# Will this change to a Trainium2 kernel pass its check?

The kernel runs 3 model parts in a row (vitl, musicgen, llama1b) on the 8 cores of one Trainium2 chip. It is written with Tile and Bass and kept as a source tree under src/, which a build step joins into one file. The check builds it, runs it in the instruction-level simulator with the race detector on, and compares the outputs with a reference. The source before the change passes.

## The change

~~~diff
--- a/src/llama1b/combine.py
+++ b/src/llama1b/combine.py
@@ -2,15 +2,13 @@
 from src.common.order import whole
 from src.common.vectors import vec
 from src.llama1b.config import L
-def run(k, tiles):
-    nc, (scaled, added) = k.nc, k.s_heads[2:]
-    weights = {name: k.stream.w[L + name] for name, _ in tiles}
-    pieces = {id(p): p for name, kt in tiles for p in (weights[name].piece(kt), weights[name].piece(KT + kt))}
-    done = {(scaled, len(tiles)): whole(k.cols[1]), (added, len(tiles)): whole(k.cols[1], *pieces.values())}
+def run(k, name):
+    nc, (scaled, added), w = k.nc, k.s_heads[2:], k.stream.w[L + name]
+    done = {(scaled, KT): whole(k.cols[1]), (added, KT): whole(k.cols[1], *w.pieces)}
     with k.tc.tile_critical(name="llama_combine", done=done):
-        for n, (name, kt) in enumerate(tiles):
-            first, second = weights[name].at(kt), weights[name].at(KT + kt)
+        for kt in range(KT):
+            first, second = w.at(kt), w.at(KT + kt)
             nc.scalar.activation(second, second, ACT.Identity, scale=vec(k, L + "g_m", KT + kt)).then_inc(scaled, 1)
-            nc.vector.wait_ge(scaled, n + 1)
+            nc.vector.wait_ge(scaled, kt + 1)
             nc.vector.scalar_tensor_tensor(first, first, vec(k, L + "g_m", kt), second, ALU.mult, ALU.add).then_inc(added, 1)
 
--- a/src/schedule.py
+++ b/src/schedule.py
@@ -60,9 +60,9 @@
     vitl.feed_forward_gains(k)
     vitl.output(k)
     consts.last(k)
-    musicgen.head_gains(k)
     vitl.feed_forward(k)
     source.run(k)
+    musicgen.head_gains(k)
     with vitl.opened_h(k) as cc:
         finish.run(k)
         vitl.gather_h(k, cc)
@@ -78,10 +78,9 @@
     cross.attend(k, [k.hi, k.lo])
     musicgen.cross_output(k)
     musicgen.feed_forward_gains(k)
-    tiles = [(name, kt) for name in ("w_gate", "w_up") for kt in range(8)]
-    combine.run(k, tiles[:12])
+    combine.run(k, "w_gate")
     musicgen.feed_forward(k)
-    combine.run(k, tiles[12:])
+    combine.run(k, "w_up")
     k.stream.load(weights.LLAMA_ROWS, (k.go, 8))
     k.stream.load(weights.LLAMA_GATE_UP, (k.go, 9))
 def llama_layer(k):
--- a/src/weights.py
+++ b/src/weights.py
@@ -5,13 +5,13 @@
 def named(layer, *entries):
     return tuple((layer + name, *rest) for name, *rest in entries)
 FIRST = named(VITL, *HEADS)
-START = named(VITL, OUT) + named(MUSICGEN, ("w_ck", 1), ("w_cv", 1)) + named(VITL, *FEED_FORWARD) + named(MUSICGEN, *HEADS)
-VITL_OUT = named(MUSICGEN, (*OUT, 0, 3))
-VITL_FEED_FORWARD = named(MUSICGEN, (*OUT, 3, 4), ("w_cq", 4))
-VITL_FINISH = named(MUSICGEN, ("w_co", 4, 0, 3))
-MUSICGEN_HEADS = named(MUSICGEN, ("w_co", 4, 3, 4), ("w_up", 2), ("w_down", 2, 0, 1))
-MUSICGEN_OUT = named(MUSICGEN, ("w_down", 2, 1, 2)) + named(LLAMA, ("w_gate", 8), ("w_up", 8, 0, 2), ("w_up", 8, 4, 6))
-MUSICGEN_FEED_FORWARD = named(LLAMA, ("w_up", 8, 2, 4), ("w_up", 8, 6, 8))
-LLAMA_ROWS = named(LLAMA, ("w_down", 8, 0, 4))
-LLAMA_GATE_UP = named(LLAMA, ("w_down", 8, 4, 8))
+START = named(VITL, OUT, *FEED_FORWARD)
+VITL_OUT = named(MUSICGEN, *HEADS, ("w_ck", 1), ("w_cv", 1))
+VITL_FEED_FORWARD = named(MUSICGEN, OUT, ("w_cq", 4, 0, 1))
+VITL_FINISH = named(MUSICGEN, ("w_cq", 4, 1, 4))
+MUSICGEN_HEADS = named(MUSICGEN, ("w_co", 4))
+MUSICGEN_OUT = named(MUSICGEN, ("w_up", 2), ("w_down", 2)) + named(LLAMA, ("w_gate", 8))
+MUSICGEN_FEED_FORWARD = named(LLAMA, ("w_up", 8))
+LLAMA_ROWS = named(LLAMA, ("w_down", 8, 0, 3))
+LLAMA_GATE_UP = named(LLAMA, ("w_down", 8, 3, 8))
 
~~~

## Review

The change moves weight loads between stages, moves musicgen.head_gains later and splits the combine step by tensor. Which files make up src, and where would the weight stream and its memory lie?

~~~text
$ wc -l src/*
    1 src/NAME
  206 src/build.py
   31 src/common/affine.py
   27 src/common/arena.py
   28 src/common/consts.py
    8 src/common/context.py
   16 src/common/dims.py
   12 src/common/exchange.py
   16 src/common/fold.py
   30 src/common/heads.py
   79 src/common/mlp.py
    2 src/common/order.py
   26 src/common/outproj.py
   17 src/common/rank0.py
   89 src/common/rownorm.py
   16 src/common/rows_out.py
  131 src/common/selfattn.py
   54 src/common/stream.py
   44 src/common/vectors.py
    7 src/common/warm.py
   15 src/llama1b/combine.py
    8 src/llama1b/config.py
   58 src/llama1b/down.py
   30 src/llama1b/gate_up.py
   14 src/llama1b/plan.py
   18 src/llama1b/residual.py
   48 src/llama1b/rows.py
   16 src/main.py
   41 src/musicgen/blocks.py
    1 src/musicgen/config.py
   93 src/musicgen/cross.py
   14 src/musicgen/plan.py
   32 src/musicgen/source.py
  101 src/schedule.py
   40 src/vitl/blocks.py
    1 src/vitl/config.py
   13 src/vitl/finish.py
   26 src/vitl/inputs.py
   65 src/vitl/norm_in.py
   12 src/vitl/plan.py
   16 src/weights.py
 1502 total
~~~

The listing shows src/common/stream.py with 54 lines and src/common/arena.py with 27 lines as the likely homes of the weight stream and its memory. How does the stream place, load and guard weight pieces?

~~~text
$ cat -n src/common/stream.py | sed -n '1,54p'
1	from src.common.arena import RING
2	from src.common.dims import P
3	from src.common.order import whole
4	SLOTS = 8
5	def k_rows(name, src):
6	    if name.endswith(("_w_ck", "_w_cv")):
7	        view = src.rearrange("(p a) n -> p a n", p=P)
8	        return lambda kt, n: view[:, kt : kt + n, :]
9	    if src.shape[0] == 1024 and name.endswith(("_w_q", "_w_k", "_w_v", "_w_cq", "_w_up")):
10	        view = src.rearrange("(b p i) n -> p b (i n)", b=4, i=2)
11	        return lambda kt, n: view[:, kt // 2 : (kt + n) // 2, :]
12	    view = src.rearrange("(a p) n -> p a n", p=P)
13	    return lambda kt, n: view[:, kt : kt + n, :]
14	class Weight:
15	    def __init__(self, step, cols):
16	        self.step, self.cols, self.by_index = step, cols, {}
17	    @property
18	    def pieces(self):
19	        return [self.by_index[i] for i in sorted(self.by_index)]
20	    def piece(self, kt):
21	        return self.by_index[kt // self.step]
22	    def at(self, kt):
23	        return self.piece(kt)[:, kt % self.step, :]
24	class Stream:
25	    def __init__(self, k):
26	        self.k, self.at, self.n, self.w = k, 0, 0, {}
27	        self.sem = k.sems("stream", " ".join(f"s{i}" for i in range(SLOTS)))
28	    def load(self, plan, hold=None):
29	        nc, done, count = self.k.nc, {}, [0] * SLOTS
30	        with self.k.tc.tile_critical(name="stream", done=done):
31	            if hold is not None:
32	                nc.sync.wait_ge(*hold)
33	            for name, pieces, *some in plan:
34	                src = self.k.ins[name]
35	                kts, cols = src.shape[0] // P, src.shape[1]
36	                step = kts // pieces
37	                rows = k_rows(name, src)
38	                w = self.w.setdefault(name, Weight(step, cols))
39	                for i in range(*some or (0, pieces)):
40	                    size = step * cols * 2
41	                    if self.at + size > RING:
42	                        self.at = 0
43	                    t = self.k.arena.place(f"{name}_{i}", [P, step, cols], offset=self.k.arena.ring + self.at)
44	                    self.at += size
45	                    s = self.n % SLOTS
46	                    if count[s]:
47	                        nc.sync.wait_ge(self.sem[s], 16 * count[s])
48	                    source = rows(i * step, step)
49	                    out = t[:] if tuple(source.shape) == tuple(t.shape) else t[:].rearrange("p (b i) n -> p b (i n)", i=2)
50	                    nc.sync.dma_start(out=out, in_=source).then_inc(self.sem[s], 16)
51	                    count[s] += 1
52	                    done[(self.sem[s], 16 * count[s])] = whole(t)
53	                    self.n += 1
54	                    w.by_index[i] = t
~~~

The listing named src/schedule.py with 101 lines, one of the three files that the change edits. In which order do the stages and the stream loads run before the change?

~~~text
$ cat -n src/schedule.py | sed -n '1,80p'
1	from src import weights
2	from src.common import affine, consts, heads, mlp, outproj, rownorm, rows_out, selfattn, vectors
3	from src.common.stream import Stream
4	from src.llama1b import combine, down, gate_up, residual
5	from src.llama1b import plan as llama_plan
6	from src.llama1b import rows as llama_rows
7	from src.musicgen import blocks as musicgen
8	from src.musicgen import cross
9	from src.musicgen import plan as musicgen_plan
10	from src.musicgen import source
11	from src.vitl import blocks as vitl
12	from src.vitl import finish, inputs, norm_in
13	from src.vitl import plan as vitl_plan
14	def place(k):
15	    k.col, k.cols, k.vec_rows = {}, [], []
16	    vitl_plan.place(k)
17	    rownorm.place(k)
18	    heads.place(k)
19	    selfattn.place(k)
20	    outproj.place(k)
21	    affine.place(k)
22	    mlp.place(k)
23	    finish.place(k)
24	    musicgen_plan.place(k)
25	    llama_plan.place(k)
26	    residual.place(k)
27	    rows_out.place(k)
28	    k.stream = Stream(k)
29	    k.go, k.s_pool = k.sems("stream", "go pool")
30	def run(k):
31	    place(k)
32	    with k.tc.manual_schedule():
33	        start(k)
34	        vitl_layer(k)
35	        musicgen_layer(k)
36	        llama_layer(k)
37	def start(k):
38	    load = k.stream.load
39	    consts.first(k)
40	    consts.rest(k)
41	    inputs.clear(k)
42	    pid = k.nc.gpsimd.partition_id()
43	    inputs.positions(k)
44	    load(weights.FIRST)
45	    vectors.load(k, vectors.FIRST, k.nc.scalar, k.stream.sem[7])
46	    load(weights.START[:1])
47	    vectors.load(k, vectors.REST, k.nc.sync, k.s_kept)
48	    inputs.rows(k, pid)
49	    residual.build(k, pid)
50	    load(weights.START[1:])
51	    load(weights.VITL_OUT, (k.go, 2))
52	    load(weights.VITL_FEED_FORWARD, (k.go, 3))
53	    load(weights.VITL_FINISH, (k.go, 4))
54	    norm_in.run(k)
55	    vectors.turn(k, 0, (0, 1))
56	    norm_in.gains(k)
57	def vitl_layer(k):
58	    vitl.attention(k)
59	    vectors.turn(k, 1, (4, 5))
60	    vitl.feed_forward_gains(k)
61	    vitl.output(k)
62	    consts.last(k)
63	    musicgen.head_gains(k)
64	    vitl.feed_forward(k)
65	    source.run(k)
66	    with vitl.opened_h(k) as cc:
67	        finish.run(k)
68	        vitl.gather_h(k, cc)
69	    rows_out.keep(k)
70	    musicgen.query_gains(k)
71	    k.stream.load(weights.MUSICGEN_HEADS, (k.go, 5))
72	def musicgen_layer(k):
73	    musicgen.attention(k)
74	    k.stream.load(weights.MUSICGEN_OUT, (k.go, 6))
75	    musicgen.output(k)
76	    cross.queries(k)
77	    k.stream.load(weights.MUSICGEN_FEED_FORWARD, (k.go, 7))
78	    cross.attend(k, [k.hi, k.lo])
79	    musicgen.cross_output(k)
80	    musicgen.feed_forward_gains(k)
~~~

The listing named src/common/arena.py with 27 lines. How are byte ranges of SBUF reserved?

~~~text
$ cat -n src/common/arena.py | sed -n '1,27p'
1	from src.common.dims import BF16, F32, P
2	BIG, MID, WIDE, RING = 12544, 9984, 8192, 132 * 1024
3	LIMIT = 207 * 1024
4	class Arena:
5	    def __init__(self, nc, base):
6	        self.nc, self.base = nc, base
7	        self.big = base
8	        self.mid = self.big + BIG
9	        self.wide = self.mid + MID
10	        self.ring = self.wide + WIDE
11	        self.at = self.ring + RING
12	    def place(self, name, shape, dtype=BF16, offset=None):
13	        size = 2 if dtype == BF16 else 4
14	        for n in shape[1:]:
15	            size *= n
16	        if offset is None:
17	            offset = self.at
18	            self.at += (size + 63) // 64 * 64
19	        assert max(self.at, offset + size) <= LIMIT, (name, self.at)
20	        return self.nc.alloc_sbuf_tensor_at(name, shape, dtype, offset=offset)
21	class Banks:
22	    def __init__(self, nc):
23	        self.t = [nc.alloc_psum_tensor(f"bank{i}", [P, 512], F32) for i in range(8)]
24	    def f(self, i):
25	        return self.t[i][:]
26	    def h(self, i):
27	        return self.t[i][:].bitcast(BF16)
~~~

A window of src/common/stream.py that is given a hold waits on it once; pieces are placed at a cursor that wraps at RING, and the file writes no other wait against earlier tenants. Hazards: bytes overwritten before their last reader (each hold against go), cyclic waits on the sync queue, eight slot counts, gains that read unloaded pieces, and combine marks. What follows in the schedule?

~~~text
$ cat -n src/schedule.py | sed -n '80,101p'
80	    musicgen.feed_forward_gains(k)
81	    tiles = [(name, kt) for name in ("w_gate", "w_up") for kt in range(8)]
82	    combine.run(k, tiles[:12])
83	    musicgen.feed_forward(k)
84	    combine.run(k, tiles[12:])
85	    k.stream.load(weights.LLAMA_ROWS, (k.go, 8))
86	    k.stream.load(weights.LLAMA_GATE_UP, (k.go, 9))
87	def llama_layer(k):
88	    with llama_rows.opened(k) as cc:
89	        llama_rows.run(k)
90	        llama_rows.send(k, cc)
91	    rows_out.keep(k)
92	    rows_out.send(k, 1)
93	    rows_out.store(k, 0)
94	    rows_out.store(k, 1)
95	    with down.opened(k) as cc:
96	        down.residual(k)
97	        gate_up.run(k)
98	        down.shares(k)
99	        down.send(k, cc)
100	    down.total(k)
101	    down.store(k)
~~~

The previous results left open where go is raised. src/musicgen/blocks.py holds head_gains, which the change moves after source.run. Which pieces do the musicgen stages read?

~~~text
$ cat -n src/musicgen/blocks.py | sed -n '1,41p'
1	from src.common import affine, exchange, heads, mlp, outproj, rownorm, rows_out, selfattn
2	from src.common.dims import ACT, CHUNKS, P
3	from src.common.order import whole
4	from src.musicgen import source
5	from src.musicgen.config import L
6	from src.vitl import blocks as common_blocks
7	def spread(k):
8	    moved, tile = k.s_kept, common_blocks.hT_all(k)
9	    done = {(moved, n + 1): whole(k.hT[kt]) for n, kt in enumerate(rownorm.ORDER)}
10	    for q in range(CHUNKS):
11	        done[(moved, 4 * (q + 1))] += whole(k.hAll[q])
12	    with k.tc.tile_critical(name="spread", done=done):
13	        for kt in rownorm.ORDER:
14	            k.nc.vector.tensor_copy(k.hT[kt][:].rearrange("p (r t) -> p r t", r=8), tile(kt)).then_inc(moved, 1)
15	def head_gains(k):
16	    affine.fold(k, [L + "w_q", L + "w_k", L + "w_v"], (L + "g_a", L + "b_a"), k.head_bias)
17	def attention(k):
18	    lhs = lambda kt, t: k.hT[kt][:, t * P : (t + 1) * P]
19	    bias = [k.head_bias[:, i : i + 1] for i in range(3)]
20	    with exchange.opened(k, [common_blocks.mixes(k)]) as cc:
21	        spread(k)
22	        heads.project(k, L, common_blocks.hT_all(k), [*k.hAll, k.head_bias], bias[:2], rownorm.GROUPS, 22, True)
23	        selfattn.attend(k, L, True, bias[2], [k.head_bias], lhs, k.hT)
24	        common_blocks.scatter_mix(k, cc)
25	    source.gather(k)
26	    rows_out.send(k, 0)
27	def query_gains(k):
28	    affine.fold(k, [L + "w_cq"], (L + "g_c", L + "b_c"), k.cq_bias)
29	def output(k):
30	    outproj.run(k, L + "out", k.stream.w[L + "w_o"], common_blocks.mix_lhs(k), [k.mixR, k.hi], [k.hi], None, (7, 14), True, None)
31	def cross_output(k):
32	    with common_blocks.opened_h(k) as cc:
33	        lhs = lambda kt: k.cmix[:, kt, :]
34	        outproj.run(k, L + "cross_out", k.stream.w[L + "w_co"], lhs, [k.cmix], [], None, (0, 14), False, ACT.Gelu_apprx_tanh)
35	        common_blocks.gather_h(k, cc)
36	def feed_forward_gains(k):
37	    affine.fold(k, [L + "w_up"], (L + "g_m", L + "b_m"), k.hid_bias[0])
38	def feed_forward(k):
39	    with exchange.opened(k, [mlp.messages(k, g) for g in range(mlp.PIECES)]) as cc:
40	        mlp.run(k, L, common_blocks.hT_all(k), k.hAll, False, 22)
41	        common_blocks.scatter_parts(k, cc)
~~~

src/musicgen/blocks.py line 6 imports src/vitl/blocks.py. Which pieces do the vitl stages read?

~~~text
$ cat -n src/vitl/blocks.py | sed -n '1,40p'
1	from src.common import affine, exchange, heads, mlp, outproj, rownorm, selfattn
2	from src.common.dims import ACT, CHUNKS, OWN, P, PAD
3	from src.common.vectors import vec
4	from src.vitl import norm_in
5	from src.vitl.config import L
6	def hT_all(k):
7	    def tile(kt):
8	        q, at = rownorm.spot(kt)
9	        return k.hAll[q][:, :, at, :]
10	    return tile
11	def mixes(k):
12	    return k.mixR[:, : 8 * OWN].rearrange("p (r t) -> p r t", r=8)
13	def mix_lhs(k):
14	    return lambda kt: k.mixR[:, kt * OWN : kt * OWN + PAD]
15	def gather_h(k, cc):
16	    for q in range(CHUNKS):
17	        exchange.gather(cc, q, exchange.flat(k.hAll[q]), exchange.flat(k.hOwn[q]))
18	def scatter_mix(k, cc):
19	    exchange.scatter(cc, 0, mixes(k), k.mixT[:].rearrange("p (s t) -> p s t", s=8))
20	def scatter_parts(k, cc):
21	    for g in range(mlp.PIECES):
22	        exchange.scatter(cc, g, mlp.messages(k, g), k.part[g][:])
23	def opened_h(k):
24	    return exchange.opened(k, [exchange.flat(t) for t in k.hAll])
25	def attention(k):
26	    lhs = lambda kt, t: k.hT[kt][:, t * P : (t + 1) * P]
27	    with exchange.opened(k, [mixes(k)]) as cc:
28	        heads.project(k, L, lambda kt: k.hT[kt][:], [*k.hT, k.cols[0]], (vec(k, L + "b_q"), vec(k, L + "b_k")), norm_in.GROUPS)
29	        selfattn.attend(k, L, False, vec(k, L + "b_v"), k.cols[:1], lhs, k.hT)
30	        scatter_mix(k, cc)
31	def output(k):
32	    with opened_h(k) as cc:
33	        outproj.run(k, L + "out", k.stream.w[L + "w_o"], mix_lhs(k), [k.mixR, k.own, k.bias_rows], [k.own], k.bias_rows[0:1, :], (7, 14), True, ACT.Sigmoid)
34	        gather_h(k, cc)
35	def feed_forward_gains(k):
36	    affine.fold(k, [L + "w_up"], (L + "g_m", L + "b_m"), k.hid_bias[0], vec(k, L + "b_up", 0, mlp.HT), (k.hid_bias[1], 1.702))
37	def feed_forward(k):
38	    with exchange.opened(k, [mlp.messages(k, g) for g in range(mlp.PIECES)]) as cc:
39	        mlp.run(k, L, hT_all(k), k.hAll, True, 14)
40	        scatter_parts(k, cc)
~~~

The complete list of increments is still open. Which lines raise k.go, one per place, over the whole source tree?

~~~text
$ grep -rnE 'then_inc\(k\.go|[( ]go[,):]|if go|\.go\b|fold\.' src
src/vitl/norm_in.py:31:                mm.then_inc(k.go, 1)
src/vitl/finish.py:11:        fold.rows(k, [k.hi, k.lo], k.bias_rows[32:33, :], k.s_fold, 2)
src/schedule.py:29:    k.go, k.s_pool = k.sems("stream", "go pool")
src/schedule.py:51:    load(weights.VITL_OUT, (k.go, 2))
src/schedule.py:52:    load(weights.VITL_FEED_FORWARD, (k.go, 3))
src/schedule.py:53:    load(weights.VITL_FINISH, (k.go, 4))
src/schedule.py:71:    k.stream.load(weights.MUSICGEN_HEADS, (k.go, 5))
src/schedule.py:74:    k.stream.load(weights.MUSICGEN_OUT, (k.go, 6))
src/schedule.py:77:    k.stream.load(weights.MUSICGEN_FEED_FORWARD, (k.go, 7))
src/schedule.py:85:    k.stream.load(weights.LLAMA_ROWS, (k.go, 8))
src/schedule.py:86:    k.stream.load(weights.LLAMA_GATE_UP, (k.go, 9))
src/common/mlp.py:36:                mm.then_inc(k.go, 1)
src/common/fold.py:15:                        one.then_inc(k.go, 1)
src/common/outproj.py:6:def run(k, name, w, lhs, reads, terms, bias, spins, go, table=None):
src/common/outproj.py:20:                    if go and q == c == kt == 0:
src/common/outproj.py:21:                        one.then_inc(k.go, 1)
src/common/heads.py:23:                    if go and first and i == 0:
src/common/heads.py:24:                        one.then_inc(k.go, 1)
src/llama1b/rows.py:13:        fold.rows(k, [k.hi, k.lo], None, ready, 10)
src/llama1b/gate_up.py:23:                        one.then_inc(k.go, 1)
~~~

The grep showed an increment of k.go at src/common/mlp.py 36. When in the feed-forward is go raised, and which pieces are read after it?

~~~text
$ cat -n src/common/mlp.py | sed -n '1,79p'
1	from src.common.dims import ACT, ALU, F32, KT, OWN, P, PAD, TOK
2	from src.common import rownorm, warm
3	from src.common.order import whole
4	HT = 4
5	PIECES = 2
6	ORDER = (0, 1, 4, 5, 2, 3, 6, 7)
7	def place(k):
8	    ar = k.arena
9	    k.sig = [ar.place(f"sig{i}", [P, TOK], F32, offset=ar.mid + 1536 * i) for i in range(2)]
10	    k.hidT = ar.place("hidT", [P, HT, TOK], offset=ar.mid + 3072)
11	    k.part = [ar.place(f"part{g}", [P, 8, 4 * OWN], offset=ar.big + 3072 * g) for g in range(PIECES)]
12	    k.parts = [ar.place(f"parts{g}", [P, 8 * 4 * OWN + PAD - OWN], offset=ar.big + 6144 + 3136 * g) for g in range(PIECES)]
13	    k.hid_bias = [ar.place(f"hid_bias{i}", [P, HT], F32) for i in range(2)]
14	    k.s_mlp = k.sems("mlp", "up sig hid down even odd clear")
15	def tile(i):
16	    return i % 4 // 2, i // 4 * 2 + i % 2
17	def messages(k, g):
18	    return k.parts[g][:, : 8 * 4 * OWN].rearrange("p (r f) -> p r f", r=8)
19	def run(k, layer, rhs, reads, quick, spins):
20	    nc, banks, (up, sig, hid, down, even, odd, clear) = k.nc, k.banks, k.s_mlp
21	    w_up, w_down = k.stream.w[layer + "w_up"], k.stream.w[layer + "w_down"]
22	    done = {(up, HT): whole(*w_up.pieces, *reads) + warm.spun(k), (hid, HT): whole(*banks.t[0:4], k.hid_bias[0]), (down, KT): whole(*w_down.pieces, k.hidT), (clear, PIECES): whole(*k.parts)}
23	    for g in range(PIECES):
24	        done[(even, 2 * g + 2)] = whole(k.part[g], *(banks.t[4:7] if g == PIECES - 1 else []))
25	        done[(odd, 2 * g + 2)] = whole(k.part[g], *(banks.t[0:7] if g == PIECES - 1 else []))
26	    if quick:
27	        done[(sig, HT)] = []
28	        done[(hid, HT)] += whole(*k.sig, k.hid_bias[1])
29	    low = [banks.f(m)[:, :TOK] for m in range(HT)]
30	    high = [banks.f(b)[:, :TOK] for b in (4, 5, 6, 0, 1, 2, 3, 4)]
31	    def upward(m, half):
32	        for n in range(4 * half, 4 * half + 4):
33	            kt = rownorm.ORDER[n]
34	            mm = nc.tensor.matmul(low[m], w_up.at(kt)[:, m * P : (m + 1) * P], rhs(kt), start=n == 0, stop=n == KT - 1)
35	            if m == n == 0:
36	                mm.then_inc(k.go, 1)
37	        if half:
38	            mm.then_inc(up, 1)
39	    def hidden(m):
40	        nc.scalar.wait_ge(up, m + 1)
41	        if quick:
42	            if m >= 2:
43	                nc.scalar.wait_ge(hid, m - 1)
44	            nc.scalar.activation(k.sig[m % 2][:], low[m], ACT.Sigmoid, bias=k.hid_bias[1][:, m : m + 1], scale=1.702).then_inc(sig, 1)
45	            nc.vector.wait_ge(sig, m + 1)
46	            nc.vector.scalar_tensor_tensor(k.hidT[:, m, :], low[m], k.hid_bias[0][:, m : m + 1], k.sig[m % 2][:], ALU.add, ALU.mult).then_inc(hid, 1)
47	        else:
48	            nc.scalar.activation(k.hidT[:, m, :], low[m], ACT.Gelu_apprx_tanh, bias=k.hid_bias[0][:, m : m + 1]).then_inc(hid, 1)
49	    def downward(n, first, last):
50	        i = ORDER[n]
51	        for m in range(first, last):
52	            nc.tensor.wait_ge(hid, m + 1)
53	            mm = nc.tensor.matmul(high[n], w_down.at(m)[:, i * P : (i + 1) * P], k.hidT[:, m, :], start=m == 0, stop=m == HT - 1)
54	        if last == HT:
55	            mm.then_inc(down, 1)
56	    with k.tc.tile_critical(name=layer + "mlp", done=done):
57	        for g in range(PIECES):
58	            nc.gpsimd.memset(k.parts[g][:, 8 * 4 * OWN :], 0.0).then_inc(clear, 1)
59	        warm.spin(k, spins)
60	        for half in range(2):
61	            for m in range(HT):
62	                upward(m, half)
63	        for m in range(HT):
64	            hidden(m)
65	        for n in range(3):
66	            downward(n, 0, HT - 1)
67	        for n in range(KT):
68	            if n == KT - 1:
69	                nc.tensor.wait_ge(even, 1)
70	            downward(n, HT - 1 if n < 3 else 0, HT)
71	            g, at = tile(ORDER[n])
72	            out = k.part[g][:, :, at * OWN : (at + 1) * OWN]
73	            src = high[n].rearrange("p (s t) -> p s t", s=8)
74	            if n % 2:
75	                nc.scalar.wait_ge(down, n + 1)
76	                nc.scalar.copy(out, src).then_inc(odd, 1)
77	            else:
78	                nc.vector.wait_ge(down, n + 1)
79	                nc.vector.tensor_copy(out, src).then_inc(even, 1)
~~~

musicgen.head_gains calls affine.fold, which rescales weight pieces. Which engines and semaphores does src/common/affine.py use, and what do its marks cover?

~~~text
$ cat -n src/common/affine.py | sed -n '1,31p'
1	from src.common.dims import ALU, KT, P
2	from src.common.order import whole
3	from src.common.vectors import vec
4	BANK = 1
5	def place(k):
6	    k.s_affine = k.sems("affine", "mm scaled made")
7	def fold(k, names, norm, out, add=None, times=None):
8	    nc, (mm, scaled, made) = k.nc, k.s_affine
9	    weights = [k.stream.w[n] for n in names]
10	    tiles = [(w, m) for w in weights for m in range(w.cols // P)]
11	    ps = k.banks.f(BANK)[:, : len(tiles)]
12	    gain, bias = norm
13	    done = {(mm, 1): whole(k.cols16), (scaled, KT * len(weights)): whole(*(p for w in weights for p in w.pieces)), (made, 1): whole(k.banks.t[BANK])}
14	    last = (made, 2 if times else 1)
15	    done[last] = done.get(last, []) + whole(out, *([times[0]] if times else []), k.cols[1])
16	    with k.tc.tile_critical(name="affine", done=done):
17	        for i, (w, m) in enumerate(tiles):
18	            for kt in range(KT):
19	                one = nc.tensor.matmul(ps[:, i : i + 1], w.at(kt)[:, m * P : (m + 1) * P], vec(k, bias, kt, 1, k.cols16), start=kt == 0, stop=kt == KT - 1)
20	        one.then_inc(mm, 1)
21	        nc.vector.wait_ge(mm, 1)
22	        if add is None:
23	            nc.vector.tensor_copy(out[:], ps).then_inc(made, 1)
24	        else:
25	            nc.vector.tensor_tensor(out[:], ps, add, ALU.add).then_inc(made, 1)
26	        for w in weights:
27	            for kt in range(KT):
28	                nc.vector.tensor_scalar(w.at(kt), w.at(kt), vec(k, gain, kt), None, ALU.mult).then_inc(scaled, 1)
29	        if times:
30	            nc.vector.wait_ge(made, 1)
31	            nc.vector.tensor_scalar(times[0][:], out[:], times[1], None, ALU.mult).then_inc(made, 1)
~~~

source.run reads the w_ck and w_cv pieces, which the change loads in the window VITL_OUT behind go at 2. Which semaphores, tiles and banks does src/musicgen/source.py use?

~~~text
$ cat -n src/musicgen/source.py | sed -n '1,32p'
1	from src.common import exchange
2	from src.common.dims import ALU, P
3	from src.common.order import whole
4	from src.musicgen.config import L
5	from src.musicgen.plan import MT
6	def run(k):
7	    nc, w = k.nc, k.stream.w
8	    turned, copied, mm, out = k.s_heads
9	    ps = k.banks.h(5)[:, : MT * P].rearrange("p (k r) -> p k r", k=MT)
10	    both = k.banks.f(6)[:, : 2 * P].rearrange("p (i c) -> p i c", i=2)
11	    done = {(turned, 1): whole(k.mem, k.ident), (copied, 1): whole(k.banks.t[5])}
12	    done |= {(mm, 1): whole(k.memT, *w[L + "w_ck"].pieces, *w[L + "w_cv"].pieces), (out, 2): whole(k.ckvOwn, k.banks.t[6])}
13	    with k.tc.tile_critical(name="source", done=done):
14	        for kt in range(MT):
15	            one = nc.tensor.transpose(ps[:, kt, :], k.mem[:, kt::MT], k.ident[:])
16	        one.then_inc(turned, 1)
17	        nc.vector.wait_ge(turned, 1)
18	        nc.vector.tensor_copy(k.memT[:], ps).then_inc(copied, 1)
19	        nc.tensor.wait_ge(copied, 1)
20	        for i, name in enumerate(("w_ck", "w_cv")):
21	            for kt in range(MT):
22	                a, b = w[L + name].at(kt), k.memT[:, kt, :]
23	                if i:
24	                    a, b = b, a
25	                one = nc.tensor.matmul(both[:, i, :], a, b, start=kt == 0, stop=kt == MT - 1)
26	        one.then_inc(mm, 1)
27	        nc.vector.wait_ge(mm, 1)
28	        nc.vector.tensor_scalar(k.ckvOwn[:, 0, :], both[:, 0, :], 0.125, None, ALU.mult).then_inc(out, 1)
29	        nc.vector.tensor_copy(k.ckvOwn[:, 1, :], both[:, 1, :]).then_inc(out, 1)
30	def gather(k):
31	    with exchange.opened(k, [exchange.flat(k.ckv)], stream="rows") as cc:
32	        exchange.gather(cc, 0, exchange.flat(k.ckv), exchange.flat(k.ckvOwn))
~~~

Whether any instruction on the sync queue sits behind a hold and feeds the stage that raises go is open. Which lines of src issue work on sync or start DMAs?

~~~text
$ grep -rnE '\.sync\b|dma_start|sync\.|^(HT|KT|D|OWN|PAD|OUT|PAIRS|ROWS|CHUNKS|HALF|TOK|P)\b.*=|KT,.* = ' src
src/vitl/inputs.py:10:            k.nc.sync.dma_start(out=k.xs[t][:], in_=k.ins[L + "x"][t * P : (t + 1) * P, :]).then_inc(came[t], 16)
src/vitl/inputs.py:18:    pool, sync, came, mem = k.nc.gpsimd, k.nc.sync, k.s_pool, k.s_rows
src/vitl/inputs.py:23:            pool.dma_start(out=k.own[PAD * c : PAD * c + OWN, :], in_=own).then_inc(came, 16)
src/vitl/inputs.py:24:        sync.dma_start(out=k.mem[:], in_=k.ins["musicgen_mem"][:, :]).then_inc(mem, 16)
src/vitl/inputs.py:26:            sync.dma_start(out=k.bias_rows[32 * i : 32 * i + 1, :], in_=k.ins[L + name].rearrange("(a f) -> a f", a=1)).then_inc(mem, 16)
src/schedule.py:47:    vectors.load(k, vectors.REST, k.nc.sync, k.s_kept)
src/common/rank0.py:17:            k.nc.sync.dma_start(out=out, in_=rows)
src/common/dims.py:8:P = 128
src/common/dims.py:9:TOK = 384
src/common/dims.py:10:OWN = TOK // CORES
src/common/dims.py:11:D = 1024
src/common/dims.py:12:KT = D // P
src/common/dims.py:13:HALF = 512
src/common/dims.py:14:PAD = 64
src/common/dims.py:15:CHUNKS, CHUNK = 2, 256
src/common/stream.py:32:                nc.sync.wait_ge(*hold)
src/common/stream.py:47:                        nc.sync.wait_ge(self.sem[s], 16 * count[s])
src/common/stream.py:50:                    nc.sync.dma_start(out=out, in_=source).then_inc(self.sem[s], 16)
src/common/mlp.py:4:HT = 4
src/common/vectors.py:20:            queue.dma_start(out=halves[2 * v : 2 * v + 2, :], in_=k.ins[name].rearrange("(c f) -> c f", c=2)).then_inc(came, 16)
src/common/vectors.py:24:            queue.dma_start(out=rows[at : at + r, :], in_=k.ins[name].rearrange("(r c) -> r c", r=r)).then_inc(came, 16)
src/llama1b/down.py:58:    k.nc.sync.dma_start(out=k.outs[2].rearrange("p (r f) -> p r f", r=8), in_=k.lall[:])
src/llama1b/config.py:3:ROWS = 96
src/llama1b/config.py:6:PAIRS = 4
src/llama1b/config.py:7:HT = 8
src/llama1b/config.py:8:OUT = 256
~~~

Apart from the stream's own lines (stream.py 32, 47 and 50), the sync uses printed sit ahead of the holds in start, or in rank0.py 17 and down.py 58. The open question is whether the changed kernel passes the check.

## Verdict

1. The change reorders piece loads, moves head_gains behind source.run, and combines w_gate, then w_up.
2. Ring bytes, in units of 4096 of 33 (arena.py 2): vitl pieces 0-9.5, musicgen q/k/v to 11, ck/cv to 11.75, w_o 15.75, w_cq 19.75, w_co 23.75, up/down 27.75, gate 0-4 to 32.75. Gate 5-7 wrap to 0-3, w_up 3-11, w_down 11-19. The tenants overwritten have their readers earlier in schedule.py.
3. go: norm_in 1, vitl output 2, mlp 3, finish 4, heads 5, output 6, mlp 7, llama rows 8, gate_up 9. Each stage that raises n needs windows held at n-1 or less: source and head_gains need 2, finish follows; w_cq (3 and 4) is read after finish; w_co (5) after go 5; up and w_gate (6) before go 7, down (6) in the mlp that raises it; w_up (7) is combined after the mlp. No cycle appears.
4. Slots: repeats within one load wait at stream.py 47.
5. Combine: KT is 8, so both marks reach 8; all pieces of each tensor are loaded and scaled once before gate_up.
6. head_gains writes bank 1 after the mlp, which used it; done lists bank, pieces and bias. rownorm, selfattn and exchange stay unread, weighed as a small open risk. The heaviest risk, a cycle through go, closes.

Forecast: passes.

## The check

~~~text
tile_stack_vitl_musicgen_llama1b.py: 39 modules, 1333 lines
Relative error of output 0 in the simulator: 3.787e-03
Relative error of output 1 in the simulator: 5.749e-03
Relative error of output 2 in the simulator: 6.957e-03
1 passed
~~~

## What the pass rests on

The check passed, with relative errors 3.787e-03, 5.749e-03 and 6.957e-03, so the forecast held. The change newly put w_q, w_k, w_v, w_ck and w_cv of musicgen behind the hold on k.go at 2. Does the kernel stop if that hold asks for 4, a count raised only behind their first readers on the tensor queue?

The hold value 2 at src/schedule.py line 51 lets the VITL_OUT window start once the output projection has begun, before source.run and musicgen.head_gains read its pieces on the tensor engine. The fourth increment of k.go stands in fold.rows of vitl finish, behind both readers on that same engine. With 4 the sync queue waits for finish, the tensor engine waits in source.run for w_ck, and neither can advance, so the kernel should deadlock.

~~~diff
--- a/src/schedule.py
+++ b/src/schedule.py
@@ -48,7 +48,7 @@
     inputs.rows(k, pid)
     residual.build(k, pid)
     load(weights.START[1:])
-    load(weights.VITL_OUT, (k.go, 2))
+    load(weights.VITL_OUT, (k.go, 4))
     load(weights.VITL_FEED_FORWARD, (k.go, 3))
     load(weights.VITL_FINISH, (k.go, 4))
     norm_in.run(k)
~~~

deadlock: the sync queue waits for k.go at 4 while the tensor engine waits in source.run for the w_ck piece, likely in the run on semaphores named stream_go and stream_s6.

~~~text
tile_stack_vitl_musicgen_llama1b.py: 39 modules, 1333 lines
E   concourse.bass_interp.DeadlockException: Deadlock detected!
Core 7 deadlocked waiting for Sem144 (stream_go), sem=3 is_ge 4 in I-315
Core 7 deadlocked waiting for Sem111 (heads_k), sem=1 is_ge 2 in I-1052
Core 7 deadlocked waiting for Sem142 (stream_s6), sem=32 is_ge 48 in I-1040
Core 7 deadlocked waiting for Sem101 (norm_st), sem=11 is_ge 19 in I-6580
Core 7 deadlocked waiting for Sem106 (norm_out), sem=2 is_ge 3 in I-6589
(cores stuck: [0, 1, 2, 3, 4, 5, 6, 7]; every core's waits and its program are in check.log)
1 failed
~~~

## Why

In src/schedule.py the changed kernel loads the pieces of VITL_OUT, now w_q, w_k, w_v, w_ck and w_cv of musicgen, on the sync queue once k.go reaches 2. Their first readers, source.run and musicgen.head_gains, stand ahead of finish.run, whose fold.rows raises k.go once more. With the hold set to 4, the run deadlocked: core 7 waited for stream_go with sem=3 is_ge 4, and for stream_s6 with sem=32 is_ge 48. That bears out the part of the hold; the runs do not isolate the ring offsets, the new position of head_gains or the split of combine. In the versions that passed, each held window asked for a count of k.go raised ahead of the first readers of its pieces; in the version that failed, VITL_OUT asked for a count raised behind them.

Read before the verdict: src/common/stream.py:1-54, src/schedule.py:1-80, src/common/arena.py:1-27, src/schedule.py:80-101, src/musicgen/blocks.py:1-41, src/vitl/blocks.py:1-40, src/common/mlp.py:1-79, src/common/affine.py:1-31, src/musicgen/source.py:1-32.
